# Will this change to a Trainium2 kernel pass its check?

The kernel runs 3 model parts in a row (w2v, aftf, olmo1) on the 8 cores of one Trainium2 chip. It is written with Tile and Bass and kept as a source tree under src/, which a build step joins into one file. The check builds it, runs it in the instruction-level simulator with the race detector on, and compares the outputs with a reference. The source before the change passes.

## The change

~~~diff
--- a/src/common/consts.py
+++ b/src/common/consts.py
@@ -4,6 +4,7 @@
     "ident": (203 * KB, (128, 128), BF16, 0, 17),
     "power": (203 * KB + 256, (128, 8), F32, 0, 17),
     "warm": (203 * KB + 288, (128, 8), F32, 0, 0),
+    "held": (203 * KB + 320, (1, 8), F32, 0, 17),
     "ones": (204 * KB, (1, 512), BF16, 0, 17),
     "ident_f": (64 * KB + 512, (128, 128), F32, 0, 0),
 }
--- a/src/common/exchange.py
+++ b/src/common/exchange.py
@@ -10,6 +10,10 @@
         K.round = (cc, iter(cc.sems))
         yield
         assert next(K.round[1], None) is None, "the round has transfers left"
+def hold(K, s, mark):
+    s.pool.wait(mark)
+    s.pool.tick(K.nc.gpsimd.memset(K.A["held"][:, :], 0.0))
+    s.last(s.pool, K.A["held"])
 def send(K, dst, src, later, **how):
     cc, sems = K.round
     arrived = next(sems)
--- a/src/olmo1/gateup.py
+++ b/src/olmo1/gateup.py
@@ -1,6 +1,7 @@
+from src.common import exchange
 from src.common.section import section
 from src.common.types import ACTF, ALU
-def quarter(K, q, loads=()):
+def quarter(K, q, loads=(), hold=False):
     nc, a = K.nc, K.A
     z, hid = a["z3_d"], a[f"hid3_s{q}"]
     half = q // 2
@@ -24,4 +25,6 @@
             s.free(done, a.pair[j], sg)
         s.last(s.pe, z)
         s.last(s.dve, hid)
+        if hold:
+            exchange.hold(K, s, full)
 
--- a/src/schedule.py
+++ b/src/schedule.py
@@ -104,12 +104,14 @@
         olmo1_fold.steps(K, fold)
         warm.run(K, 20)
         z3()
+        for q in range(2):
+            gateup.quarter(K, q, () if q else olmo1_load.down(K, "dn01", "dn10", "dn11"), hold=q == 1)
         scatter(K, "pB_d0", "pB_s0")
         scatter(K, "pB_d1", "pB_s1")
     names = ("p2_1_d0", "p2_1_d1", "p3_d0", "p3_d1", "y0_root", "y1_root1", "y2_root0", "y2_root1")
     with exchange.round_of(K, 8, *names):
-        for q in range(4):
-            gateup.quarter(K, q, () if q else olmo1_load.down(K, "dn01", "dn10", "dn11"))
+        for q in range(2, 4):
+            gateup.quarter(K, q)
         stores.store(K, *stores.stripe_moves(K, a["y0_root"], w2v.A.stripes), (K.outs[1][0:256, :], a["y1_root0"][:, :]))
         mlp.run(K, D, downs=range(8))
         scatter(K, "p2_1_d0", "p2_1_s0")
~~~

## Review

The change moves two gateup quarters ahead of the scatters pB_d0 and pB_d1 and adds a gpsimd hold. What does src/schedule.py run around lines 104 to 117, and which tensors are named in the exchange rounds before and after?

~~~text
$ cat -n src/schedule.py | sed -n '60,135p'
60	        attend.steps(K, both, 5)
61	        pA()
62	        scatter(K, "mixB_d", "mixB_s")
63	        aftf_load.cast(K)
64	    with exchange.round_of(K, 5, "x1_d", "hB_d", "mix2_d", "h2_d0", "h2_d1"):
65	        finish.run(K, A, ("stg2", 0))
66	        enter.run(K, a["yA"])
67	        project.matmuls(K, B)
68	        project.columns(K, aftf_groups.ENTER)
69	        x1 = gather(K, "x1_d", "x1_s", later=True)
70	        project.norm(K, B)
71	        project.columns(K, B)
72	        x1()
73	        gather(K, "hB_d", "hB_s")
74	        near.flip(K)
75	        warm.run(K, 20)
76	        mix.run(K, aftf_load.late(K) + olmo1_load.gate_up(K, "up11"))
77	        scatter(K, "mix2_d", "mix2_s")
78	        mlp.run(K, B, (0, 1))
79	        project.matmuls(K, P, olmo1_load.gate_up(K, "up10", "gate10"))
80	        project.norm(K, P)
81	        mlp.run(K, B, (2,))
82	        for p in (C, D):
83	            project.columns(K, p)
84	            gather(K, p.hd, p.h)
85	        mlp.run(K, B, (3,), (0, 1))
86	        fold = olmo1_fold.Fold(K, 1)
87	        olmo1_fold.steps(K, fold, 8)
88	    with exchange.round_of(K, 7, "p2_0_d0", "p2_0_d1", "z3_d", "pB_d0", "pB_d1", "y0_root", "y1_root0"):
89	        mlp.run(K, C, range(4), range(4))
90	        scatter(K, "p2_0_d0", "p2_0_s0")
91	        mlp.run(K, C, downs=range(4, 8))
92	        scatter(K, "p2_0_d1", "p2_0_s1")
93	        mlp.run(K, B, downs=(2, 3, 4))
94	        finish.run(K, C, ("stg2", 2), olmo1_load.gate_up(K, "gate11") + olmo1_load.down(K, "dn00"))
95	        olmo1_enter.run(K, a["y2"])
96	        mlp.run(K, B, downs=(5, 6))
97	        olmo1_enter.columns(K)
98	        z3 = gather(K, "z3_d", "z3_s", later=True)
99	        stores.send_stripes(K, a["y0_root"], w2v.A.stripes, a["yA"])
100	        stores.send_rows(K, a["y1_root0"], a["y2"][0:32, :])
101	        mlp.run(K, B, downs=(7,))
102	        mlp.run(K, D, range(4))
103	        down.residual(K)
104	        olmo1_fold.steps(K, fold)
105	        warm.run(K, 20)
106	        z3()
107	        scatter(K, "pB_d0", "pB_s0")
108	        scatter(K, "pB_d1", "pB_s1")
109	    names = ("p2_1_d0", "p2_1_d1", "p3_d0", "p3_d1", "y0_root", "y1_root1", "y2_root0", "y2_root1")
110	    with exchange.round_of(K, 8, *names):
111	        for q in range(4):
112	            gateup.quarter(K, q, () if q else olmo1_load.down(K, "dn01", "dn10", "dn11"))
113	        stores.store(K, *stores.stripe_moves(K, a["y0_root"], w2v.A.stripes), (K.outs[1][0:256, :], a["y1_root0"][:, :]))
114	        mlp.run(K, D, downs=range(8))
115	        scatter(K, "p2_1_d0", "p2_1_s0")
116	        scatter(K, "p2_1_d1", "p2_1_s1")
117	        for c in range(4):
118	            down.part(K, c)
119	            if c % 2:
120	                scatter(K, f"p3_d{c // 2}", f"p3_s{c // 2}")
121	            if c == 1:
122	                finish.run(K, B)
123	                stores.send_stripes(K, a["y0_root"], w2v.B.stripes, a["yB"])
124	        stores.store(K, *stores.stripe_moves(K, a["y0_root"], w2v.B.stripes))
125	        down.total(K, 0)
126	        stores.send_rows(K, a["y2_root0"], a["y3"][:, 0:1024])
127	        finish.run(K, D)
128	        stores.send_rows(K, a["y1_root1"], a["y2"][32:64, :])
129	        stores.store(K, (K.outs[2][:, 0:1024], a["y2_root0"][:, :]))
130	        down.total(K, 1)
131	        stores.send_rows(K, a["y2_root1"], a["y3"][:, 1024:2048])
132	    stores.store(K, (K.outs[1][256:512, :], a["y1_root1"][:, :]))
133	    stores.store(K, (K.outs[2][:, 1024:2048], a["y2_root1"][:, :]))
134	def gather(K, dst, src, later=False):
135	    return exchange.gather(K, K.A[dst][:, :, :], K.A[src][:, :, :], later)
~~~

Lines 88 to 116 show z3() waiting, then the two pB scatters, and the quarters in the following round with seven names before and eight after. How do round_of, send and scatter in src/common/exchange.py allocate, wait and use the gpsimd engine?

~~~text
$ cat -n src/common/exchange.py | sed -n '1,80p'
1	from contextlib import contextmanager
2	from concourse import mybir
3	from concourse.replica_groups import get_cc_xor_peer_info
4	from src.common.section import whole
5	from src.common.types import CORES, GROUPS
6	@contextmanager
7	def round_of(K, transfers, *filled):
8	    outs = [whole(K.A[n]) for n in filled]
9	    with K.tc.collective(replica_groups=GROUPS, shared_outs=outs, sems=transfers) as cc:
10	        K.round = (cc, iter(cc.sems))
11	        yield
12	        assert next(K.round[1], None) is None, "the round has transfers left"
13	def send(K, dst, src, later, **how):
14	    cc, sems = K.round
15	    arrived = next(sems)
16	    with K.nc.named_scope("send_" + src.tensor.name):
17	        inc = cc.remote_dma_broadcast_einops(dst, src, remote_sem=arrived, **how)
18	        if later:
19	            return lambda: cc.wait_inc(arrived, inc, acquire=[dst], block_collective=True)
20	        cc.wait_inc(arrived, inc, acquire=[dst])
21	def gather(K, dst, src, later=False):
22	    flat = src if len(src.shape) == 2 else src.rearrange("p k t -> p (k t)")
23	    return send(K, dst, flat, later, repeat="R p c -> S p R c")
24	def scatter(K, dst, src, later=False):
25	    return send(K, dst, src, later, rearrange="R p S c -> S p R c")
26	def to_root(K, dst, parts):
27	    cc, sems = K.round
28	    arrived = next(sems)
29	    for place, src in parts(0):
30	        K.nc.scalar.dma_start(out=place, in_=src)
31	    for arm in K.tc.SwitchCoreId([mybir.EngineType.Pool], n=128):
32	        rank = arm.logical % CORES
33	        if rank:
34	            peer = get_cc_xor_peer_info(arm.logical, rank)
35	            for place, src in parts(rank):
36	                cc.remote_dma(place, src, remote_sem=arrived, pid=peer.peer_pid, routing_id=peer.peer_routing_id, dma_engine_mask=peer.peer_dma_mask)
37	        else:
38	            masks = [get_cc_xor_peer_info(arm.logical + r, r).peer_dma_mask for r in range(1, CORES)]
39	            cc.wait_entry_barrier(synchronizes=[whole(dst)])
40	            cc.wait_inc(arrived, len(parts(0)) * sum(m.bit_count() for m in masks), acquire=[whole(dst)])
~~~

The schedule lines show where the quarters move, ahead of both pB scatters. What does gateup.quarter in src/olmo1/gateup.py load, wait on, write and free, and what is the mark named full that the hold is given?

~~~text
$ cat -n src/olmo1/gateup.py | sed -n '1,40p'
1	from src.common.section import section
2	from src.common.types import ACTF, ALU
3	def quarter(K, q, loads=()):
4	    nc, a = K.nc, K.A
5	    z, hid = a["z3_d"], a[f"hid3_s{q}"]
6	    half = q // 2
7	    with section(K, f"gateup{q}") as s:
8	        for j in range(2):
9	            ps, sg = a.pair[j], a[f"sg{j}"]
10	            for i, w in enumerate(("gate", "up")):
11	                for c in range(8):
12	                    piece = a[f"{w}{half}0"]
13	                    lhsT = piece[:, c, :].rearrange("p (m j) -> p m j", j=4)[:, :, 2 * (q % 2) + j]
14	                    s.last(s.pe, piece)
15	                    step = nc.tensor.matmul(ps[:, i, 0:256], lhsT=lhsT, rhs=z[:, :, 32 * c : 32 * c + 32], start=c == 0, stop=c == 7)
16	                full = s.pe.tick(step)
17	                if s.pe.n == 1:
18	                    K.stream.put(K, s, loads, full)
19	                if i == 0:
20	                    s.act.wait(full)
21	                    ready = s.act.tick(nc.scalar.activation(out=sg[:, :], in_=ps[:, 0, 0:256], func=ACTF.Silu))
22	            s.dve.wait(full, ready)
23	            done = s.dve.tick(nc.vector.tensor_tensor(out=hid[:, j, :], in0=sg[:, :], in1=ps[:, 1, 0:256], op=ALU.mult))
24	            s.free(done, a.pair[j], sg)
25	        s.last(s.pe, z)
26	        s.last(s.dve, hid)
~~~

The schedule lines left open how sections build their marks and waits. What do wait, tick, last and free do in src/common/section.py, which src/olmo1/gateup.py imports according to the change?

~~~text
$ cat -n src/common/section.py | sed -n '1,80p'
1	from contextlib import contextmanager
2	ENGINES = ("tensor", "scalar", "vector", "gpsimd")
3	def whole(t):
4	    return t[tuple(slice(None) for _ in t.shape)]
5	class Clock:
6	    def __init__(self, section, engine, sem):
7	        self.section, self.engine, self.sem, self.n, self.seen = section, engine, sem, 0, {}
8	    def tick(self, step):
9	        step.then_inc(self.sem, 1)
10	        self.n += 1
11	        return self, self.n
12	    def wait(self, *marks):
13	        for clock, n in marks:
14	            if clock.section is self.section and self.seen.get(clock, 0) < n:
15	                self.seen[clock] = n
16	                self.engine.wait_ge(clock.sem, n)
17	class Section:
18	    def __init__(self, nc, sems, done):
19	        self.done, self.at_end, self.loads = done, {}, {}
20	        self.sp = Clock(self, nc.sync, None)
21	        self.clocks = [Clock(self, getattr(nc, e), sem) for e, sem in zip(ENGINES, sems)]
22	        self.pe, self.act, self.dve, self.pool = self.clocks
23	    def free(self, mark, *tensors):
24	        self.done.setdefault((mark[0].sem, mark[1]), []).extend(map(whole, tensors))
25	    def last(self, clock, *tensors):
26	        for t in tensors:
27	            self.at_end[clock, t.name] = t
28	    def close(self):
29	        for (clock, _), t in self.at_end.items():
30	            self.free((clock, clock.n), t)
31	        for c in self.clocks:
32	            if c.n:
33	                self.done.setdefault((c.sem, c.n), [])
34	@contextmanager
35	def section(K, name):
36	    done = {}
37	    with K.nc.named_scope(name), K.tc.tile_critical(name=name, done=done):
38	        s = Section(K.nc, K.sems, done)
39	        yield s
40	        s.close()
~~~

The waits written in quarter take marks of its own section. Where do the plans place hid3_s, sg, z3, pB, dn and gate or up tiles?

~~~text
$ grep -rnE '"?(hid3_|sg[0-9{"]|z3_|pB_|dn[0-9{]|gate[0-9{]|up[0-9{])|203 \* KB|PLAN|pair' src
src/olmo1/down.py:11:                    dn, hid = a[f"dn{j // 4}{j // 2 % 2}"], a[f"hid3_s{j // 2}"]
src/olmo1/down.py:17:            s.free(clock.tick(copy(dst, ps.rearrange("p (n s t) -> p n s t", n=2, s=8))), out, a.pair[half])
src/olmo1/down.py:27:        s.last(s.act, a["y1T"], a.pair[3])
src/olmo1/down.py:43:        s.last(s.dve, y, a.pair[2], a.pair[3])
src/olmo1/gateup.py:5:    z, hid = a["z3_d"], a[f"hid3_s{q}"]
src/olmo1/gateup.py:7:    with section(K, f"gateup{q}") as s:
src/olmo1/gateup.py:9:            ps, sg = a.pair[j], a[f"sg{j}"]
src/olmo1/gateup.py:24:            s.free(done, a.pair[j], sg)
src/olmo1/plan.py:3:AT = {"gate00": 0, "gate01": 8, "up00": 46, "up01": 54, "gate10": 16, "gate11": 54, "up10": 8, "up11": 54}
src/olmo1/plan.py:4:SPAN = {"gate00": (2, 15), "up00": (2, 15), "gate01": (2, 8), "up01": (2, 8), "gate10": (11, 16), "up10": (9, 16), "gate11": (13, 15), "up11": (9, 12)}
src/olmo1/plan.py:5:DOWN = {"dn00": (70, 13), "dn01": (78, 13), "dn10": (165, 16), "dn11": (26, 16)}
src/olmo1/plan.py:6:PLAN = {
src/olmo1/plan.py:11:    "z3_s": (67 * KB, (128, 8, 32), BF16, 15, 16),
src/olmo1/plan.py:12:    "z3_d": (135 * KB, (128, 8, 256), BF16, 11, 16),
src/olmo1/plan.py:13:    **{f"hid3_s{q}": ((62 + q) * KB, (128, 2, 256), BF16, 16, 17) for q in range(4)},
src/olmo1/plan.py:14:    "sg0": (193 * KB, (128, 256), F32, 16, 16),
src/olmo1/plan.py:15:    "sg1": (194 * KB, (128, 256), F32, 16, 16),
src/olmo1/enter.py:15:    z, z3 = a["zg2"], a["z3_s"]
src/olmo1/enter.py:25:            s.free(clock.tick(step), z3, a.pair[2])
src/schedule.py:17:PLAN = {**consts.PLAN, **w2v_plan.PLAN, **aftf_plan.PLAN, **olmo1_plan.PLAN}
src/schedule.py:21:        K = Kernel(tc, ins, outs, arena.Arena(nc, slab, PLAN))
src/schedule.py:40:        qkv.run(K, 0, load.second(K) + olmo1_load.vectors(K) + olmo1_load.gate_up(K, "up00", "up01"))
src/schedule.py:42:        qkv.run(K, 1, olmo1_load.gate_up(K, "gate00"))
src/schedule.py:43:        load_(K, "olmo1_0", olmo1_load.gate_up(K, "gate01") + aftf_load.vectors(K))
src/schedule.py:76:        mix.run(K, aftf_load.late(K) + olmo1_load.gate_up(K, "up11"))
src/schedule.py:79:        project.matmuls(K, P, olmo1_load.gate_up(K, "up10", "gate10"))
src/schedule.py:88:    with exchange.round_of(K, 7, "p2_0_d0", "p2_0_d1", "z3_d", "pB_d0", "pB_d1", "y0_root", "y1_root0"):
src/schedule.py:94:        finish.run(K, C, ("stg2", 2), olmo1_load.gate_up(K, "gate11") + olmo1_load.down(K, "dn00"))
src/schedule.py:98:        z3 = gather(K, "z3_d", "z3_s", later=True)
src/schedule.py:107:        scatter(K, "pB_d0", "pB_s0")
src/schedule.py:108:        scatter(K, "pB_d1", "pB_s1")
src/schedule.py:112:            gateup.quarter(K, q, () if q else olmo1_load.down(K, "dn01", "dn10", "dn11"))
src/common/warm.py:8:        s.last(s.pe, ident, K.A.pair[3])
src/common/arena.py:22:        self.pair = [nc.alloc_psum_tensor(f"pair{i}", [128, 2, 512], F32) for i in range(PAIRS)]
src/common/arena.py:26:        return self.pair[i // 2][:, i % 2, :]
src/common/arena.py:28:        return self.pair[i // 2][:, i % 2, :].bitcast(BF16)
src/common/mlp.py:28:            s.last(s.act, hid, a[p.vec], a.pair[3])
src/common/mlp.py:44:            s.last(e, out, a.pair[3])
src/common/project.py:14:            s.free(s.pe.tick(mm), a.pair[half])
src/common/project.py:29:        s.last(s.dve, z, a.pair[0], a.pair[1])
(80 lines in all)
~~~

The w2v plan is one of four joined in src/schedule.py line 17. The grep showed pB and y tiles in the round but not their placing. Where does src/w2v/plan.py put pB_s0, pB_d0, pB_d1 and other tiles whose bytes dn01, dn10, dn11, hid3 or sg may share?

~~~text
$ cat -n src/w2v/plan.py | sed -n '1,53p'
1	from src.common.types import BF16, F32
2	KB = 1024
3	PLAN = {
4	    **{f"xt{t}": ((46 + 2 * t) * KB, (128, 1024), BF16, 0, 0) for t in range(5)},
5	    "xe1": (56 * KB, (80, 1024), BF16, 0, 0),
6	    "h0_s": (58 * KB, (128, 8, 80), BF16, 0, 1),
7	    "h0_0": (0, (128, 8, 640), BF16, 0, 1),
8	    "h0_1": (10 * KB, (128, 8, 640), BF16, 0, 1),
9	    "wq1": (121 * KB, (128, 8, 128), BF16, 0, 1),
10	    "wk1": (123 * KB, (128, 8, 128), BF16, 0, 1),
11	    "wv1": (125 * KB, (128, 8, 128), BF16, 0, 1),
12	    "vT": (190 * KB, (128, 640), BF16, 1, 1),
13	    "qA": (135 * KB, (128, 512), BF16, 1, 6),
14	    "qB": (136 * KB, (128, 768), BF16, 1, 6),
15	    "kT": (137 * KB + 512, (128, 1280), BF16, 1, 6),
16	    "v": (140 * KB, (128, 10, 128), BF16, 1, 6),
17	    "p0": (142 * KB + 512, (128, 640), BF16, 2, 6),
18	    "p1": (142 * KB + 1792, (128, 640), BF16, 2, 6),
19	    "p2": (142 * KB + 3072, (128, 640), BF16, 2, 6),
20	    "p3": (142 * KB + 4352, (128, 640), BF16, 2, 6),
21	    **{f"pT{i}": ((181 * KB, 147 * KB + 512)[i // 2] + 4480 * (i % 2), (128, 5, 448), BF16, 2, 6) for i in range(4)},
22	    "wo1": (70 * KB, (128, 8, 1024), BF16, 0, 7),
23	    "wup1": (86 * KB, (128, 8, 512), BF16, 0, 9),
24	    "wdn1": (94 * KB, (128, 4, 1024), BF16, 0, 11),
25	    "xA": (102 * KB, (64, 1024), F32, 0, 8),
26	    "xB": (106 * KB, (96, 1024), F32, 0, 13),
27	    "xAb": (110 * KB, (64, 1024), BF16, 0, 1),
28	    "xBb": (112 * KB, (96, 1024), BF16, 0, 1),
29	    "mixA_s": (114 * KB, (128, 8, 64), BF16, 2, 4),
30	    "mixA_d": (115 * KB, (128, 8, 64), BF16, 0, 4),
31	    "mixB_s": (116 * KB, (128, 8, 96), BF16, 3, 7),
32	    "mixB_d": (117 * KB + 512, (128, 8, 96), BF16, 0, 7),
33	    "hA_s": (121 * KB, (128, 8, 64), BF16, 4, 6),
34	    "hB_s": (122 * KB, (128, 8, 96), BF16, 7, 9),
35	    "hA_d": (127 * KB, (128, 8, 512), BF16, 0, 6),
36	    "hB_d": (143 * KB, (128, 8, 768), BF16, 7, 9),
37	    "hidA": (159 * KB, (128, 4, 512), BF16, 6, 6),
38	    "hidB": (159 * KB, (128, 4, 768), BF16, 9, 11),
39	    **{f"pA_s{h}": (165 * KB + 4096 * h, (128, 8, 256), BF16, 6, 8) for h in range(2)},
40	    **{f"pA_d{h}": (173 * KB + 4096 * h, (128, 8, 256), BF16, 0, 8) for h in range(2)},
41	    **{f"pB_s{h}": (181 * KB + 6144 * h, (128, 8, 384), BF16, 11, 13) for h in range(2)},
42	    **{f"pB_d{h}": (143 * KB + 6144 * h, (128, 8, 384), BF16, 11, 13) for h in range(2)},
43	    "yA": (193 * KB, (64, 1024), BF16, 8, 10),
44	    "yB": (195 * KB, (96, 1024), BF16, 13, 14),
45	    "vec1_b": (199 * KB, (128, 40), BF16, 0, 1),
46	    "vec1": (197 * KB, (128, 40), F32, 0, 13),
47	    "bo1": (66 * KB, (96, 1024), BF16, 0, 1),
48	    "bd1": (68 * KB, (96, 1024), BF16, 0, 13),
49	    "st1": (62 * KB + 512, (128, 6, 16), F32, 0, 1),
50	    "stg1": (197 * KB + 768, (128, 2, 16), F32, 4, 13),
51	    "att1": (63 * KB, (128, 20, 4), F32, 2, 6),
52	    "zg": (64 * KB, (96, 1024), BF16, 4, 7),
53	}
~~~

The plans give yA stages 8 to 10 and sg0 and sg1 stage 16: sg0 and sg1 at 193 and 194 KB lie on yA (193 to 195 KB), which line 99 sends within the round now holding quarters 0 and 1. Hazards are sg over yA and Pool order. Where does lib/ define collectives, remote sends and critical sections?

~~~text
$ grep -rnE 'def (collective|tile_critical|wait_inc|remote_dma|remote_dma_broadcast_einops|wait_entry_barrier|manual_schedule|SwitchCoreId|_?critical\w*|wait_exit\w*)\b' lib/concourse
(library or docs, not printed)
~~~

src/schedule.py line 99 calls stores.send_stripes with yA. What does src/common/stores.py send, and through which of the routines in exchange.py?

~~~text
$ cat -n src/common/stores.py | sed -n '1,14p'
1	from src.common import exchange
2	from src.w2v.config import rows
3	def send_stripes(K, dst, stripes, src):
4	    def parts(rank):
5	        return [(rows(dst, first, step, 32 * rank, 32), src[32 * h : 32 * h + 32, :]) for h, (first, step) in enumerate(stripes)]
6	    exchange.to_root(K, dst, parts)
7	def send_rows(K, dst, src):
8	    exchange.to_root(K, dst, lambda rank: [(dst[32 * rank : 32 * rank + 32, :], src)])
9	def store(K, *moves):
10	    with K.tc.If(K.rank == 0):
11	        for dst, src in moves:
12	            K.nc.sync.dma_start(out=dst, in_=src)
13	def stripe_moves(K, src, stripes):
14	    return [(rows(K.outs[0], first, step, 0, 256), rows(src, first, step, 0, 256)) for first, step in stripes]
~~~

stores.send_stripes passes yA to exchange.to_root. The grep in lib/concourse put remote_dma at line 1108 of lib/concourse/tile.py. Does a remote send hold its source tile until local completion?

~~~text
$ cat -n lib/concourse/tile.py | sed -n '1108,1187p'
(library or docs, not printed)
~~~

lib/concourse/tile.py lines 1108 to 1139 showed that for a remote_dma without local_sem Tile picks the completion semaphore that frees its source. Which docs pages describe tile_critical, done, its semaphore clearing and Pool inside it?

~~~text
$ grep -rnE 'tile_critical|critical section|gpsimd_drain|done=' docs
(library or docs, not printed)
~~~

The docs grep put section rules at docs/trainium-docs/programming-models/02-tile.md lines 118 to 160. What does entry to a section with done wait for, on which engines, and how are the counts reset?

~~~text
$ cat -n docs/trainium-docs/programming-models/02-tile.md | sed -n '116,166p'
(library or docs, not printed)
~~~

Pool now carries the wait of hold between the z3 wait and the pB sends. Which docs lines say whether a manual schedule keeps the traced order of each queue, or whether an instruction can pass ahead on Pool?

~~~text
$ grep -rnE 'manual_schedule|traced order|high.priority' docs/trainium-docs/programming-models/02-tile.md
(library or docs, not printed)
~~~

Inside its region and under the default scheduler, a manual schedule without an engine list has each engine issue in written order, so hold is issued behind the z3 wait and earlier sends. Does the changed kernel build and run clean?

## Verdict

1. The change runs gateup quarters 0 and 1, with the dn loads, before the pB scatters instead of in the next round, and adds a Pool memset of held that waits for quarter 1's last matmul.
2. sg0 and sg1 (193, 194 KB) lie on yA, sent at schedule.py line 99. By tile.py 1121, a send without local_sem gets from Tile a completion semaphore that frees its source. pB_s1 ends at 193 KB.
3. Counts: hold in exchange.py ticks Pool once, and section.py lists that value in done. By line 157 of 02-tile.md, the wait_ge of a body on a listed semaphore has the count at entry added, so the counts of earlier sections do not meet it.
4. Heaviest risk, deadlock: Pool holds the pB sends until quarter 1's last matmul is done. Manual order (02-tile.md line 184, inside the region and under the default scheduler) keeps the z3 wait and the earlier sends ahead. Quarter 1 reads z3_d, gate00 and up00 and needs neither pB nor round 8, so Pool moves on. PSUM use in down.residual and fold was not fully read and is weighed as likely safe.

Forecast: passes.

## The check

~~~text
tile_stack_w2v_aftf_olmo1.py: 37 modules, 1245 lines
Relative error of output 0 in the simulator: 3.564e-03
Relative error of output 1 in the simulator: 4.761e-03
Relative error of output 2 in the simulator: 5.818e-03
1 passed
~~~

## What the pass rests on

The changed kernel passed, with output errors of 3.564e-03, 4.761e-03 and 5.818e-03. The quarters read z3_d behind the z3 wait in the changed schedule. Where in lib/ is the read check that says potentially conflicting or uninitialized raised, so that its failure can be told from a race?

~~~text
$ grep -rnE 'potentially conflicting|uninitialized read|class RaceCondition|RaceCondition\b' lib/concourse
(library or docs, not printed)
~~~

In the changed source, which lines touch z3, z3_d, or call quarter and hold, so that the order to be removed is exact?

~~~text
$ grep -rnE 'z3\(|z3_d|quarter\(|hold\(|hold=' src
src/olmo1/gateup.py:4:def quarter(K, q, loads=(), hold=False):
src/olmo1/gateup.py:6:    z, hid = a["z3_d"], a[f"hid3_s{q}"]
src/olmo1/gateup.py:29:            exchange.hold(K, s, full)
src/olmo1/plan.py:12:    "z3_d": (135 * KB, (128, 8, 256), BF16, 11, 16),
src/schedule.py:88:    with exchange.round_of(K, 7, "p2_0_d0", "p2_0_d1", "z3_d", "pB_d0", "pB_d1", "y0_root", "y1_root0"):
src/schedule.py:98:        z3 = gather(K, "z3_d", "z3_s", later=True)
src/schedule.py:106:        z3()
src/schedule.py:108:            gateup.quarter(K, q, () if q else olmo1_load.down(K, "dn01", "dn10", "dn11"), hold=q == 1)
src/schedule.py:114:            gateup.quarter(K, q)
src/common/exchange.py:13:def hold(K, s, mark):
~~~

The grep showed src/schedule.py line 106 announcing z3 ahead of the moved quarters at line 108, and race_detector.pyi lines 41 and 42 as the classes RaceCondition and SemaphoreRace; the lines of the read check were not shown. How should the kernel fail with z3() written behind quarters 0 and 1?

The change rests on the written order of z3() at src/schedule.py line 106 ahead of quarters 0 and 1. That wait_inc with acquire makes the later PE reads of z3_d wait for the peers' arrivals. Behind the quarters it announces too late: the matmuls of gateup0 read z3_d with no wait for the arrivals that z3() announces. Pool, held behind quarter 1's last matmul, does not delay them. The kernel should fail on z3_d at a matmul of gateup0, either because the read finds bytes of an earlier tensor or because the race detector sees no order.

~~~diff
--- a/src/schedule.py
+++ b/src/schedule.py
@@ -103,9 +103,9 @@
         down.residual(K)
         olmo1_fold.steps(K, fold)
         warm.run(K, 20)
-        z3()
         for q in range(2):
             gateup.quarter(K, q, () if q else olmo1_load.down(K, "dn01", "dn10", "dn11"), hold=q == 1)
+        z3()
         scatter(K, "pB_d0", "pB_s0")
         scatter(K, "pB_d1", "pB_s1")
     names = ("p2_1_d0", "p2_1_d1", "p3_d0", "p3_d1", "y0_root", "y1_root1", "y2_root0", "y2_root1")
~~~

The build should succeed and the run should fail in gateup0 on a PE read of z3_d: likely the read check reports uninitialized or conflicting bytes on some worker; a RaceCondition between the peers' write and that matmul is the second possibility.

~~~text
tile_stack_w2v_aftf_olmo1.py: 37 modules, 1245 lines
E   concourse.bass_interp.WorkerRaceCondition: Worker process crashed during simulation: 1 (exit code 1), 2 (exit code 1), 3 (exit code 1), 4 (exit code 1), 5 (exit code 1), 6 (exit code 1), 7 (exit code 1), 8 (exit code 1)
E   Worker 1 raised bass_rust.RaceCondition: Multi-core race on timed_kernel/z3_d_221: prior op issued by core 0, current op issued by core 0 (detected on core 0)
E   READ(timed_kernel/z3_d_221) without proper synchronization with prior op WRITE(timed_kernel/z3_d_221) that updates collective_5_88 to 18, but this READ only waited on collective_5_88 >= 16.
E   Prior Instruction I-2337 :  PL RemoteDMABroadcastHostgenTriggerAnt wait:S[DMAHOSTGEN0_88]>=64 out=[dt.bfloat16@timed_kernel/z3_d_221_set:[[2048, 128], [1, 2048]]] in=[dt.bfloat16@timed_kernel/z3_s_220_set:[[256, 128], [1, 256]]] contiguous_bytes=512 remote_sem=118 remote_sem_name=collective_5_88 local_sem_update=SyncUpdate(sync_type='semaphore', id=130, ant_name='DMAHOSTGEN0_88', update_mode='sem-add-imm', update_value=16, update_reg=None) src_stride_d=0 src_stride_i=262144 src_stride_j=0 dst_stride_s=512 dst_stride_i=262144 dst_stride_j=0 dim_i=128 dim_j=1 dst_shared=False cce=0 cce_dtype=0 replica_group_size=8 port_peer_only=False  layer=timed_kernel/send_timed_kernel/z3_s_220
E   Current Instruction I-2888 :  PE Matmult wait:S[DMAHOSTGEN0_88]>=80 out=[dt.float32@pair0_set:[[1024, 128], [1, 256]]] in=[dt.bfloat16@timed_kernel/z3_d_221_set:[[2048, 128], [256, 8], [1, 32]], dt.bfloat16@timed_kernel/gate00_202_set:[[4096, 128], [4, 128]]] start_tensor_calc=True stop_tensor_calc=False tile_size=(128, 128) tile_position=(0, 0)  layer=timed_kernel/gateup0
E   Prior WRITE AP: PhysicalAccessPattern(ap=[[2048, 128], [1, 256]], offset=0, dtype=dt.bfloat16, dynamic_ap_info=None, memref='timed_kernel/z3_d_221', memsetref='timed_kernel/z3_d_221_set', shape_register=None, bass_ap=None)
E   Current READ AP: PhysicalAccessPattern(ap=[[2048, 128], [256, 8], [1, 32]], offset=0, dtype=dt.bfloat16, dynamic_ap_info=None, memref='timed_kernel/z3_d_221', memsetref='timed_kernel/z3_d_221_set', shape_register=None, bass_ap=None)
E   Shadow view of prior WRITE:304
E   Shadow view of current READ:1531
E   Prior Instruction Traceback:
E     File "test_sim_stack_w2v_aftf_olmo1.py", line 1161, in test_tile_stack_w2v_aftf_olmo1
E       _rtest()
E     File "test_sim_stack_w2v_aftf_olmo1.py", line 867, in test_tile_stack_w2v_aftf_olmo1
E       _ret = tile_stack_w2v_aftf_olmo1_kernel(tc, ins, outs)
E     File "src/main.py:6, in tile_stack_w2v_aftf_olmo1_kernel
E       schedule__run(tc, ins, outs)
E     File "src/schedule.py:23, in schedule__run
E       schedule__stages(K)
E     File "src/schedule.py:98, in schedule__stages
E       z3 = schedule__gather(K, "z3_d", "z3_s", later=True)
E     File "src/schedule.py:137, in schedule__gather
E       return common_exchange__gather(K, K.A[dst][:, :, :], K.A[src][:, :, :], later)
E     File "src/common/exchange.py:27, in common_exchange__gather
E       return common_exchange__send(K, dst, flat, later, repeat="R p c -> S p R c")
E     File "src/common/exchange.py:21, in common_exchange__send
E       inc = cc.remote_dma_broadcast_einops(dst, src, remote_sem=arrived, **how)
E     File "concourse/tile.py", line 989, in remote_dma_broadcast_einops
E     File "concourse/bass.py", line 830, in remote_dma_broadcast_einops
E   Current Instruction Traceback:
E     File "test_sim_stack_w2v_aftf_olmo1.py", line 1161, in test_tile_stack_w2v_aftf_olmo1
E       _rtest()
E     File "test_sim_stack_w2v_aftf_olmo1.py", line 867, in test_tile_stack_w2v_aftf_olmo1
E       _ret = tile_stack_w2v_aftf_olmo1_kernel(tc, ins, outs)
E     File "src/main.py:6, in tile_stack_w2v_aftf_olmo1_kernel
E       schedule__run(tc, ins, outs)
E     File "src/schedule.py:23, in schedule__run
E       schedule__stages(K)
E     File "src/schedule.py:107, in schedule__stages
...
E     File "src/olmo1/gateup.py:16, in olmo1_gateup__quarter
E       step = nc.tensor.matmul(ps[:, i, 0:256], lhsT=lhsT, rhs=z[:, :, 32 * c : 32 * c + 32], start=c == 0, stop=c == 7)
E   caused by RuntimeError: in instruction I-2888: OpDebugInfo(OpDebugInfoData { op_name: None, tensorizer_id: None, filename: Some("tile_stack_w2v_aftf_olmo1.py"), lineno: Some(687), bass_funcname: Some("olmo1_gateup__quarter"), kernel_name: Some("test_tile_stack_w2v_aftf_olmo1:timed_kernel/gateup0"), 
E   (The other workers' errors are in this exception's `raised`, and on stderr.)
1 failed
~~~

## Why

In the changed src/schedule.py, z3() at line 106 stands ahead of quarters 0 and 1, and its wait_inc in src/common/exchange.py names z3_d in acquire. With z3() written behind those quarters, the run ended in a RaceCondition: a matmul of gateup0 read z3_d after a wait on collective_5_88 for 16, while the broadcast that wrote z3_d updates that semaphore to 18. That run bears out the place of z3() alone; the runs do not isolate the hold on Pool, the reuse of yA's bytes by sg0 and sg1, or the down loads. With z3() written before the first gateup quarter the kernel passed, and with z3() behind quarters 0 and 1 it raced on z3_d.

Read before the verdict: src/schedule.py:60-135, src/common/exchange.py:1-80, src/olmo1/gateup.py:1-40, src/common/section.py:1-80, src/w2v/plan.py:1-53, src/common/stores.py:1-14, lib/concourse/tile.py:1108-1187, docs/trainium-docs/programming-models/02-tile.md:116-166.
